# Will this change to a Trainium2 kernel pass its check?

The kernel runs 4 model parts in a row (eva02, gmlpl, whispd, pythia410) on the 8 cores of one Trainium2 chip. It is written with Tile and Bass and kept as a source tree under src/, which a build step joins into one file. The check builds it, runs it in the instruction-level simulator with the race detector on, and compares the outputs with a reference. The source before the change passes.

## The change

~~~diff
--- a/src/common/columns.py
+++ b/src/common/columns.py
@@ -11,6 +11,7 @@
         self.cols = zone.take(f"{prefix}_cols", [128, n], F32)
         self.n, self.bank, self.vectors = n, bank, vectors
         self.scaled = None
+        self.copies = []
     def clear(self, env):
         env.nc.vector.memset(self.rows[:], 0.0)
     def loads(self):
@@ -41,6 +42,10 @@
                 block = self.block(*self.scaled[:2])
                 wait(env.nc.scalar, u)
                 u = s.act(env.nc.scalar.mul(block, block, self.scaled[2]))
+            for tensor, dst, name, n in self.copies:
+                wait(env.nc.scalar, u)
+                u = s.act(env.nc.scalar.copy(dst, self.block(name, n)[:self.widths[name]]))
+                s.keep(u, tensor)
             s.keep(t, ident, self.rows)
             s.keep(u, self.cols)
             return u
--- a/src/eva02/ffn.py
+++ b/src/eva02/ffn.py
@@ -41,8 +41,8 @@
     def statistics(self, i, hid):
         w, s = self.w, self.s
         wait(self.env.nc.vector, hid)
-        st = s.dve(self.env.nc.vector.bn_stats(out=w.hst[:, i, :], in_=w.hid[:, i, :]))
-        s.keep(st, w.hid, w.hst)
+        st = s.dve(self.env.nc.vector.bn_stats(out=w.hst[0][:, i, :], in_=w.hid[:, i, :]))
+        s.keep(st, w.hid, w.hst[0])
         return st
     def multiply(self, i, silu):
         return self.statistics(i, self.product(i, silu))
--- a/src/eva02/own.py
+++ b/src/eva02/own.py
@@ -24,7 +24,7 @@
         wait(nc.scalar, w.ln.read[h])
         copied = s.act(nc.scalar.copy(w.x1[:, ps.cols(h)], ps[h]))
     if pipe:
-        env.fill.put(s, 2, (7, 4))
+        env.fill.put(s, 3, (7, 4))
         pipe.exponential(pipe.round + 1)
         pipe.ahead = True
     done = row_apply_parts(env, s, w.ln, w.xn, w.x1, [t, copied])
@@ -55,22 +55,17 @@
         s.dve(nc.vector.tensor_tensor(out=w.pick[:, b, :n], in0=pick(k, len(slots), i), in1=spread, op=Alu.mult))
     t = s.used[bank] = s.dve(nc.vector.tensor_copy(w.lin[:, rows], lin))
     s.keep(t, w.pick, w.lin, k.ident, k.picks[16][0], *env.arena.homes([bank]))
-def gain_and_bias(env, s, p, k, banks, free):
-    nc, a = env.nc, env.arena
-    wait(nc.vector, free)
-    for i, name in enumerate(("g_hid", "b_hid")):
-        u = s.dve(nc.vector.tensor_copy(p.gbcol[:, :, i], p.cols2.block(name, c.FFK)[:c.FFW, :]))
-    s.keep(u, p.cols2.cols)
-    wait(nc.tensor, u, free, *[s.used.get(bank) for bank in banks])
-    for h, bank in enumerate(banks):
-        for j in range(c.FFK):
-            mm = nc.tensor.matmul(a.bank(bank, 512, 2), lhsT=p.gbcol[:, j, :], rhs=p.wdown[:, j, h * 512:(h + 1) * 512], start=j == 0, stop=j == c.FFK - 1)
-        t = s.pe(mm)
-        wait(nc.scalar, t)
-        u = s.used[bank] = s.act(nc.scalar.copy(p.gbrow[:, h * 512:(h + 1) * 512], a.bank(bank, 512, 2)))
-        s.keep(u, *a.homes([bank]))
+def gain_and_bias(env, p, h, s, bank):
+    nc, cols, ps = env.nc, slice(h * 512, h * 512 + 512), env.arena.bank(bank, 512, 2)
+    for j in range(c.FFK):
+        mm = nc.tensor.matmul(ps, lhsT=p.gbcol[:, j, :], rhs=p.wdown[:, j, cols], start=j == 0, stop=j == c.FFK - 1)
+    t = s.pe(mm)
+    yield
+    wait(nc.scalar, t)
+    u = s.act(nc.scalar.copy(p.gbrow[:, cols], ps))
     s.keep(t, p.gbcol, p.wdown)
     s.keep(u, p.gbrow)
+    return u
 def seed_ffn(env, s, p, k, w, pair, whole):
     eye = k.ident[:32, :32]
     seeds = [(k.ones[:, :32], p.brow[1]), (w.lin[:, :32], p.gb)] + [(eye, high(w.x1)), (eye, w.xo)] * whole
--- a/src/eva02/pieces.py
+++ b/src/eva02/pieces.py
@@ -5,12 +5,12 @@
 class Pieces:
     def __init__(self, env, p, k, w):
         self.env, self.nc, self.p, self.k, self.w, self.last = env, env.nc, p, k, w, w.n - 1
-    def down(self, fill):
+    def turn(self, fill):
         for j in range(c.FFK):
             fill.add(lambda s, bank, j=j: self.turn_hidden(s, bank, (j,), range(self.last)))
-        for i in range(self.last):
-            for h in range(2):
-                fill.add(lambda s, bank, i=i, h=h: self.down_half(s, bank, i, h), needs=i + h == 0)
+    def down(self, fill, i):
+        for h in range(2):
+            fill.add(lambda s, bank, h=h: self.down_half(s, bank, i, h), needs=i + h == 0)
     def gates(self, fill):
         for g in range(2):
             fill.add(lambda s, bank, g=g: self.gate_half(s, bank, g))
@@ -37,8 +37,8 @@
         wait(nc.vector, t, self.made if s is self.section else None)
         u = s.dve(nc.vector.tensor_tensor(out=w.hid[:, i, :], in0=ps, in1=silu[:], op=Alu.mult))
         wait(nc.vector, u)
-        v = s.dve(nc.vector.bn_stats(out=w.hst[:, i, :], in_=w.hid[:, i, :]))
-        s.keep(v, w.hid, w.hst, silu)
+        v = s.dve(nc.vector.bn_stats(out=w.hst[1][:, 0, :], in_=w.hid[:, i, :]))
+        s.keep(v, w.hid, w.hst[1], silu)
         return v
     def turn_hidden(self, s, bank, blocks, slots):
         nc, p, w, n = self.nc, self.p, self.w, len(slots) * 128
--- a/src/eva02/plan.py
+++ b/src/eva02/plan.py
@@ -43,6 +43,7 @@
         env.eva_part_end = {}
         self.w = {w: Wave(env, a["wave_" + w], k, w) for w in c.WAVES}
         self.gbcol = t("e_gbcol", [c.FFW, c.FFK, 2])
+        self.cols2.copies = [(self.gbcol, self.gbcol[:, :, i], n, c.FFK) for i, n in enumerate(("g_hid", "b_hid"))]
         self.gbrow = a["wave_a"].take("e_gbrow", [2, c.D])
         self.gb = a["wave_b"].take("e_gb", [16, c.D])
         self.cols = Columns(env, a["main"], "e", 6, [(n, s("eva02_" + n), 128) for n in ("b_q", "b_k", "b_v")])
@@ -64,7 +65,7 @@
         self.xn = [t(f"e_xn2{i}_{w}", [own, width]) for i in parts]
         self.ln = NormBuffers(zone, f"e_ln2_{w}", own, c.D, k.power)
         self.hid = t(f"e_hid_{w}", [128, n, c.FF])
-        self.hst = t(f"e_hst_{w}", [128, n, STATS], F32)
+        self.hst = [t(f"e_hst{i}_{w}", [128, m, STATS], F32) for i, m in enumerate((2, 1)[:n - 1])]
         self.st_own = t(f"e_st_own_{w}", [own, 8, STATS], F32)
         self.mv = t(f"e_mv_{w}", [own, 3], F32)
         self.diag = t(f"e_diag_{w}", [own, 2, 32])
--- a/src/eva02/steps.py
+++ b/src/eva02/steps.py
@@ -101,17 +101,17 @@
         s.keep(ready[-3:], pairs[2], pairs[3])
         s.keep(ready, p.cols2.cols)
         s.used[6] = ready
-        own.seed_attention(env, s, p, k, wb, pair, ready)
         silu = [g.silu(i) for i in range(2)]
         hid, turned = [], []
         for i in range(2):
             hid.append(g.product(i, silu[i]))
             turned.append(ffn.turn_hidden(env, s, p, k, w, i, (6, 7)[i], hid[i], on_act=i == 1))
+            if i == 0:
+                own.seed_attention(env, s, p, k, wb, pair, ready)
         for i in range(2):
             g.statistics(i, hid[i])
             ffn.down_slot(env, s, p, w, i, i, turned[i], hid[i])
         s.keep(own.sum_attention(env, s, k, wb, pair), pairs[pair])
-        own.gain_and_bias(env, s, p, k, (6, 7), turned)
 def scale(env, k, p, wave, slots, bank, pieces=0):
     with Section(env, f"eva_scale_{wave}") as s:
         env.fill.put(s, pieces)
--- a/src/gmlpl/steps.py
+++ b/src/gmlpl/steps.py
@@ -31,7 +31,7 @@
     with Section(env, "gmlp_mix_a") as s:
         ps_done, mv = shared_stats.collect(env, s, k, w.st_all, w.mv, w.n, 6, c.EPS)
         s.keep(ps_done, pairs[3])
-        env.fill.put(s, 2, (7, 3))
+        env.fill.put(s, 5, (7, 3, 2, 7, 2), hold=True)
         normed = spatial.norm_gate(env, s, p, w, mv)
         mixed = spatial.mix(env, s, p, k, w, (4, 5, 6), normed, ps_done)
         s.keep(mixed, pairs[2], pairs[3], w.u)
--- a/src/schedule.py
+++ b/src/schedule.py
@@ -8,6 +8,7 @@
 from src.common.warm import Fill
 from src.eva02 import config as ec
 from src.eva02 import load as eload
+from src.eva02 import own
 from src.eva02 import steps as eva
 from src.eva02.attention import Pipeline
 from src.eva02.pieces import Pieces as EvaPieces
@@ -46,7 +47,9 @@
     eload.second(env, e, stream)
     eva.project(env, k, e, pipe)
     source = Source(env, w, k, env.fill)
-    source.add_values(env.fill, 2)
+    for h in range(2):
+        env.fill.add(lambda s, bank, h=h: own.gain_and_bias(env, e, h, s, bank))
+    source.add_keys(env.fill)
     eload.third(env, e, stream)
     wload.ffn_weights(env, w, stream)
     with meet(env, "a", ea.land[:]) as m:
@@ -61,21 +64,21 @@
             m.gather(part[:], SPREAD, a=16)
     gload.rows(env, g, stream, after=ea.rows[-1])
     wload.attention_weights(env, w, stream)
-    with meet(env, "b", eb.land[:]) as m:
+    with meet(env, "b", e.gb[:], eb.land[:]) as m:
+        m.gather(e.gbrow[:], whisp.TO_ALL)
         eva.attend(env, pipe)
         m.scatter(eb.part[:], a=16)
+    eva.low(env, e, "a")
     with meet(env, "a", ea.st_own[:], ea.land[:]) as m:
         eva.gate_and_down(env, k, e, 2)
-        m.scatter(ea.hst[:], STATS_TO_OWNERS, a=16)
+        m.scatter(ea.hst[0][:], STATS_TO_OWNERS, a=16)
         m.scatter(ea.part[:], a=16)
-    eva.low(env, e, "a")
-    with meet(env, "b", e.gb[:], eb.rows[0][:]) as m:
-        m.gather(e.gbrow[:], whisp.TO_ALL)
+    env.fill.urge(g.cols.piece(env, k.ident))
+    eva.scale(env, k, e, "a", range(2), 6, pieces=2)
+    eva.seeds(env, k, e, 1)
+    with meet(env, "b", eb.rows[0][:]) as m:
         eva.own_norm(env, k, e, "b", 2)
         m.gather(eb.xn[0][:], SPREAD, a=16)
-    env.fill.urge(g.cols.piece(env, k.ident))
-    eva.scale(env, k, e, "a", range(2), 6, pieces=1)
-    eva.seeds(env, k, e, 1)
     gload.wout(env, g, stream, after=ea.land)
     with meet(env, "a", *[r[:] for r in ga.rows]) as m:
         eva.finish(env, k, e, "a", 1, OwnNorm(env, ga))
@@ -83,7 +86,7 @@
             m.gather(part[:], SPREAD, a=16)
     with meet(env, "b", env.y0[0:2]) as m:
         m.gather(ea.out[:], TO_DRAM, a=16)
-    eva.pieces(env, k, 3)
+    eva.pieces(env, k, 1, warmers=3)
     eva.gate(env, k, e, "b", [0], (0, 2))
     with meet(env, "a", ga.st_all[:]) as m:
         gmlp.project_in(env, k, g, "a")
@@ -95,14 +98,17 @@
     eva.gate(env, k, e, "b", [1], (0, 0))
     down = EvaPieces(env, e, k, eb)
     down.gates(env.fill)
+    down.turn(env.fill)
+    down.down(env.fill, 0)
+    source.add_values(env.fill, 2)
+    down.down(env.fill, 1)
+    source.add_values(env.fill, 4)
+    down.rest(env.fill)
     with meet(env, "a", eb.st_own[0:32], w.land[:, 0, :], eb.st_own[32:48], ga.land[:], w.xb[:], env.y1[0:2], eb.land[:, 0:2, :], w.mg[:]) as m:
-        m.scatter(eb.hst[:, 0:2, :], STATS_TO_OWNERS, a=16)
+        m.scatter(eb.hst[0][:], STATS_TO_OWNERS, a=16)
         gmlp.mix(env, k, g)
-        down.down(env.fill)
-        source.add_values(env.fill, 4)
-        down.rest(env.fill)
         m.scatter(g.part3[:], whisp.TO_OWNERS, a=wc.OWN)
-        m.scatter(eb.hst[:, 2:3, :], STATS_TO_OWNERS, a=16)
+        m.scatter(eb.hst[1][:], STATS_TO_OWNERS, a=16)
         gmlp.partials(env, k, g)
         m.scatter(ga.part[:], a=16)
         whisp.enter_rows(env, k, w, g.bout, 1)
@@ -117,6 +123,7 @@
         eva.store(env, ea)
         pload.keys(env, q, stream, pcache.CHUNKS[:3], after=w.xn)
         m.gather(w.mix[:], STATS)
+    enter = Enter(env, g, k, gb)
     with meet(env, "a", gb.rows[0][:], w.pays[:]) as m:
         norm = OwnNorm(env, gb)
         eva.finish(env, k, e, "b", 2, norm)
@@ -124,8 +131,7 @@
         m.gather(gb.xn[0][:], SPREAD, a=16)
         whisp.cross_attend(env, k, w)
         m.scatter(w.pay[:], "R (S a) n -> S a R n", a=wc.OWN)
-    eva.pieces(env, k, len(env.fill.left), (7, 6))
-    enter = Enter(env, g, k, gb)
+    eva.pieces(env, k, 1)
     wload.output_weights(env, w, stream, "co", after=w.mixt)
     pload.keys(env, q, stream, pcache.CHUNKS[3:])
     pload.down(env, q, stream, 1)
--- a/src/whispd/source.py
+++ b/src/whispd/source.py
@@ -6,9 +6,10 @@
         self.env, self.nc, self.p, self.k = env, env.nc, p, k
         for kt in range(c.KT):
             fill.add(lambda s, bank, kt=kt: self.turn(s, bank, kt))
+        self.left = list(range(c.ST))
+    def add_keys(self, fill):
         for g, halves in ((0, (0,)), (0, (1,)), (1, (0, 1))):
             fill.add(lambda s, bank, g=g, halves=halves: self.keys(s, bank, g, halves), needs=halves == (0,))
-        self.left = list(range(c.ST))
     def add_values(self, fill, n):
         for i in self.left[:n]:
             fill.add(lambda s, bank, i=i: self.values(s, bank, i))
--- a/src/whispd/steps.py
+++ b/src/whispd/steps.py
@@ -16,12 +16,12 @@
     with Section(env, "whisp_norm") as s:
         t = row_norm(env, s, [p.ln[0]], [(p.xb[:], p.xn[:], None)], c.EPS)
         s.keep(t, p.xb, p.xn)
-        env.fill.put(s, 4, (7, 5))
-        warm(env, s, k, 1)
+        env.fill.put(s, 3, (7, 5))
+        warm(env, s, k, 2)
 def self_attend(env, k, p):
     with Section(env, "whisp_self") as s:
         ready = turn(env, s, p, k, p.xn, p.ht, (4, 6), "g_a", "b_a", None)
-        warm(env, s, k, 1)
+        warm(env, s, k, 2)
         s.keep(ready, p.xn)
         prime(env, s, k, Act.Exp)
         keys, queries = self_attention.project(env, s, p, k, ready)
@@ -43,7 +43,7 @@
         ticks = back(env, s, ps, p.mixt, p.wo, None)
         s.keep(ticks[-1], p.mixt, p.wo)
         t = norm_sum(env, s, p.ln[1], ps, ticks, p.hi, p.xn)
-        env.fill.put(s, 2, (7, 5))
+        env.fill.put(s, 3, (7, 5))
         ready = turn(env, s, p, k, p.xn, p.ht, (4, 6), "g_c", "b_c", t)
         warm(env, s, k, 1)
         low = low_part(env, s, ps, p.hi, p.lo)
~~~

## Review

The change reorders fill pieces, splits the hst tile, moves gain_and_bias into fill pieces and moves the gather of gbrow from the own_norm exchange of wave b into the earlier attend exchange. Which order of sections, fills and meets does src/schedule.py hold before the change?

~~~text
$ cat -n src/schedule.py | sed -n '1,80p'
1	from concourse import mybir
2	from concourse.mybir import dt
3	from src.common.constants import Constants
4	from src.common.env import Env
5	from src.common.exchange import SPREAD, STATS, meet
6	from src.common.shared_stats import pattern as stats_of
7	from src.common.stream import Stream
8	from src.common.warm import Fill
9	from src.eva02 import config as ec
10	from src.eva02 import load as eload
11	from src.eva02 import steps as eva
12	from src.eva02.attention import Pipeline
13	from src.eva02.pieces import Pieces as EvaPieces
14	from src.eva02.plan import Plan as EvaPlan
15	from src.gmlpl import config as gc
16	from src.gmlpl import load as gload
17	from src.gmlpl import steps as gmlp
18	from src.gmlpl.enter import OwnNorm
19	from src.gmlpl.output import own_rows
20	from src.gmlpl.pieces import Enter, Pieces as GmlpPieces
21	from src.gmlpl.plan import Plan as GmlpPlan
22	from src.pythia410 import cache as pcache
23	from src.pythia410 import config as pc
24	from src.pythia410 import load as pload
25	from src.pythia410 import steps as pythia
26	from src.pythia410.plan import Plan as PythiaPlan
27	from src.whispd import config as wc
28	from src.whispd import enter as wenter
29	from src.whispd import load as wload
30	from src.whispd import steps as whisp
31	from src.whispd.plan import Plan as WhispPlan
32	from src.whispd.source import Source
33	ZONES = (("const", 1792), ("front", 43520), ("main", 22528), ("wave_a", 33920), ("wave_b", 44288), ("side", 58496), ("link", 8192))
34	ORDERED = {mybir.EngineType.PE, mybir.EngineType.Activation, mybir.EngineType.DVE, mybir.EngineType.Pool}
35	TO_DRAM = "R (b a) d -> S b (R a) d"
36	STATS_TO_OWNERS = "R (S a) b s -> S (b a) R s"
37	def program(env, k, stream, e, g, w, q):
38	    ea, eb, ga, gb = e.w["a"], e.w["b"], g.w["a"], g.w["b"]
39	    pipe = Pipeline(env, e, k, 2)
40	    e.cols2.clear(env)
41	    w.cols.clear(env)
42	    eload.first(env, e, stream)
43	    wload.mask(env, w)
44	    wload.small(env, w, stream, e.cols2.loads())
45	    wload.source(env, w, stream)
46	    eload.second(env, e, stream)
47	    eva.project(env, k, e, pipe)
48	    source = Source(env, w, k, env.fill)
49	    source.add_values(env.fill, 2)
50	    eload.third(env, e, stream)
51	    wload.ffn_weights(env, w, stream)
52	    with meet(env, "a", ea.land[:]) as m:
53	        eva.attend(env, pipe, 4, turn_over=(e.cols2, w.cols))
54	        m.scatter(ea.part[:], a=16)
55	    gload.win(env, g, stream, after=ea.land)
56	    k.select(env)
57	    with meet(env, "a", *[r[:] for r in ea.rows]) as m:
58	        eva.attend(env, pipe, 3)
59	        eva.own_rows(env, k, e, pipe)
60	        for part in ea.xn:
61	            m.gather(part[:], SPREAD, a=16)
62	    gload.rows(env, g, stream, after=ea.rows[-1])
63	    wload.attention_weights(env, w, stream)
64	    with meet(env, "b", eb.land[:]) as m:
65	        eva.attend(env, pipe)
66	        m.scatter(eb.part[:], a=16)
67	    with meet(env, "a", ea.st_own[:], ea.land[:]) as m:
68	        eva.gate_and_down(env, k, e, 2)
69	        m.scatter(ea.hst[:], STATS_TO_OWNERS, a=16)
70	        m.scatter(ea.part[:], a=16)
71	    eva.low(env, e, "a")
72	    with meet(env, "b", e.gb[:], eb.rows[0][:]) as m:
73	        m.gather(e.gbrow[:], whisp.TO_ALL)
74	        eva.own_norm(env, k, e, "b", 2)
75	        m.gather(eb.xn[0][:], SPREAD, a=16)
76	    env.fill.urge(g.cols.piece(env, k.ident))
77	    eva.scale(env, k, e, "a", range(2), 6, pieces=1)
78	    eva.seeds(env, k, e, 1)
79	    gload.wout(env, g, stream, after=ea.land)
80	    with meet(env, "a", *[r[:] for r in ga.rows]) as m:
~~~

Before the change the order is attend b, gate_and_down a, low a, own_norm b, scale a. What follows in the old order from line 80?

~~~text
$ cat -n src/schedule.py | sed -n '80,159p'
80	    with meet(env, "a", *[r[:] for r in ga.rows]) as m:
81	        eva.finish(env, k, e, "a", 1, OwnNorm(env, ga))
82	        for part in ga.xn:
83	            m.gather(part[:], SPREAD, a=16)
84	    with meet(env, "b", env.y0[0:2]) as m:
85	        m.gather(ea.out[:], TO_DRAM, a=16)
86	    eva.pieces(env, k, 3)
87	    eva.gate(env, k, e, "b", [0], (0, 2))
88	    with meet(env, "a", ga.st_all[:]) as m:
89	        gmlp.project_in(env, k, g, "a")
90	        m.gather(ga.st_rows[:], stats_of(ga.st_all))
91	    wenter.residual_rows(env, w)
92	    wload.output_weights(env, w, stream, "o", after=ga.st_all)
93	    pload.down(env, q, stream, 0)
94	    gmlp.project_main(env, k, g, "a")
95	    eva.gate(env, k, e, "b", [1], (0, 0))
96	    down = EvaPieces(env, e, k, eb)
97	    down.gates(env.fill)
98	    with meet(env, "a", eb.st_own[0:32], w.land[:, 0, :], eb.st_own[32:48], ga.land[:], w.xb[:], env.y1[0:2], eb.land[:, 0:2, :], w.mg[:]) as m:
99	        m.scatter(eb.hst[:, 0:2, :], STATS_TO_OWNERS, a=16)
100	        gmlp.mix(env, k, g)
101	        down.down(env.fill)
102	        source.add_values(env.fill, 4)
103	        down.rest(env.fill)
104	        m.scatter(g.part3[:], whisp.TO_OWNERS, a=wc.OWN)
105	        m.scatter(eb.hst[:, 2:3, :], STATS_TO_OWNERS, a=16)
106	        gmlp.partials(env, k, g)
107	        m.scatter(ga.part[:], a=16)
108	        whisp.enter_rows(env, k, w, g.bout, 1)
109	        m.gather(w.y1[:], whisp.TO_ALL)
110	        eva.scale(env, k, e, "b", range(2), 6)
111	        eva.pieces(env, k, 4, (7, 5, 3, 2))
112	        gmlp.finish(env, k, g, "a", ea.out, 1)
113	        m.gather(ga.out[:], TO_DRAM, a=16)
114	        whisp.self_norm(env, k, w)
115	        m.scatter(eb.part[:, 0:2, :], a=16)
116	        whisp.self_attend(env, k, w)
117	        eva.store(env, ea)
118	        pload.keys(env, q, stream, pcache.CHUNKS[:3], after=w.xn)
119	        m.gather(w.mix[:], STATS)
120	    with meet(env, "a", gb.rows[0][:], w.pays[:]) as m:
121	        norm = OwnNorm(env, gb)
122	        eva.finish(env, k, e, "b", 2, norm)
123	        whisp.cross_enter(env, k, w, lambda s: norm.apply(s, eb.out, None))
124	        m.gather(gb.xn[0][:], SPREAD, a=16)
125	        whisp.cross_attend(env, k, w)
126	        m.scatter(w.pay[:], "R (S a) n -> S a R n", a=wc.OWN)
127	    eva.pieces(env, k, len(env.fill.left), (7, 6))
128	    enter = Enter(env, g, k, gb)
129	    wload.output_weights(env, w, stream, "co", after=w.mixt)
130	    pload.keys(env, q, stream, pcache.CHUNKS[3:])
131	    pload.down(env, q, stream, 1)
132	    pload.attention_weights(env, q, stream, after=w.pays)
133	    with meet(env, "a", w.xn[:]) as m:
134	        whisp.join(env, k, w, enter)
135	        m.gather(w.xn2[:], whisp.TO_ALL)
136	    pload.up(env, q, stream, after=w.xn)
137	    pload.values(env, q, stream, 1)
138	    pload.bias_rows(env, q, stream)
139	    gmlp.store(env, ga)
140	    eva.columns(env, k, q.cols)
141	    pythia.turn_keys(env, k, q, pcache.CHUNKS[:3], warmers=3)
142	    with meet(env, "a", gb.st_all[:], w.land[:, 0, :], eb.land[:, 2:3, :], w.y[:]) as m:
143	        m.gather(gb.st_rows[:], stats_of(gb.st_all))
144	        whisp.feed_forward(env, k, w, lambda s: pcache.clear(env, s, q))
145	        m.scatter(w.pd[:], whisp.TO_OWNERS, a=wc.OWN)
146	        m.scatter(eb.part[:, 2:3, :], a=16)
147	        whisp.seed_finish(env, k, w)
148	        gmlp.norm_gate(env, k, g, "b")
149	        pythia.turn_keys(env, k, q, pcache.CHUNKS[3:], (4, 5), (0, 1, 2))
150	        whisp.finish(env, k, w)
151	        m.gather(w.y2own[:], whisp.TO_ALL)
152	    pload.values(env, q, stream, 0, after=w.y)
153	    with meet(env, "b", env.y0[2:5]) as m:
154	        eva.scale(env, k, e, "b", range(2, 3), 6)
155	        eva.finish_rest(env, k, e, 1)
156	        m.gather(eb.out[:], TO_DRAM, a=16)
157	    pcache.tables(env, q)
158	    GmlpPieces(env, g, k, gb).output(env.fill)
159	    eva.pieces(env, k, 3)
~~~

How does Fill in src/common/warm.py hand out pieces, and what do hold, needs, urge and put with too few pieces do?

~~~text
$ cat -n src/common/warm.py | sed -n '1,80p'
1	from src.common.section import wait
2	BANK = 7
3	def warm(env, s, k, n):
4	    if not n:
5	        return None
6	    from_ident = k.ident[:].unsqueeze(1).to_broadcast([128, 4, 128])
7	    wait(env.nc.tensor, s.used.get(BANK))
8	    for _ in range(n):
9	        mm = env.nc.tensor.matmul(env.arena.bank(BANK), lhsT=k.ident[:], rhs=from_ident, start=True, stop=True)
10	    t = s.pe(mm)
11	    s.keep(t, k.ident, *env.arena.homes([BANK]))
12	    return t
13	def prime(env, s, k, func):
14	    wait(env.nc.scalar, s.primed)
15	    s.primed = s.act(env.nc.scalar.activation(out=k.prime[:], in_=k.ones[:, :1], func=func))
16	    s.keep(s.primed, k.prime, k.ones)
17	class Fill:
18	    def __init__(self, env):
19	        self.env, self.first, self.left, self.held = env, [], [], []
20	    def add(self, work, needs=False):
21	        self.left.append((work, needs))
22	    def urge(self, work):
23	        self.first.append((work, False))
24	    def put(self, s, n=1, banks=(BANK,), hold=False):
25	        found = bool(self.first or self.left)
26	        for i in range(min(n, len(self.first) + len(self.left))):
27	            bank = banks[i % len(banks)]
28	            work, needs = (self.first or self.left).pop(0)
29	            self.settle(s, None if needs else bank)
30	            wait(self.env.nc.tensor, *(s.used.values() if needs else [s.used.get(bank)]))
31	            body = work(s, bank)
32	            next(body)
33	            self.held.append((bank, body))
34	            if not hold:
35	                self.settle(s, bank)
36	        return found
37	    def settle(self, s, bank=None):
38	        for held in [h for h in self.held if bank in (None, h[0])]:
39	            self.held.remove(held)
40	            try:
41	                next(held[1])
42	            except StopIteration as stop:
43	                s.used[held[0]] = stop.value
44	                s.keep(stop.value, *self.env.arena.homes([held[0]]))
~~~

The fill shows pieces split into a first half and a later half that settle runs; a held piece keeps its bank past the put. How does src/common/section.py keep the used map and what happens at the end of a section?

~~~text
$ cat -n src/common/section.py | sed -n '1,80p'
1	from collections import namedtuple
2	Tick = namedtuple("Tick", "line n")
3	class Line:
4	    def __init__(self, tc, name, step=1):
5	        self.sem, self.step, self.n = tc.alloc_semaphore(name), step, 0
6	    def mark(self, inst):
7	        inst.then_inc(self.sem, self.step)
8	        self.n += self.step
9	        return Tick(self, self.n)
10	    @property
11	    def now(self):
12	        return Tick(self, self.n)
13	def flat(ticks):
14	    for t in ticks:
15	        if isinstance(t, (list, tuple)) and not isinstance(t, Tick):
16	            yield from flat(t)
17	        elif t is not None:
18	            yield t
19	def wait(engine, *ticks):
20	    top = {}
21	    for t in flat(ticks):
22	        if t.n > top.get(t.line, 0):
23	            top[t.line] = t.n
24	    for line, n in top.items():
25	        engine.wait_ge(line.sem, n)
26	class Section:
27	    def __init__(self, env, name):
28	        self.env, self.name, self.done = env, name, {}
29	        self.lines, self.kept, self.used, self.primed = env.lines, {}, {}, None
30	    def __enter__(self):
31	        for line in self.lines.values():
32	            line.n = 0
33	        self.guard = self.env.tc.tile_critical(name=self.name, done=self.done)
34	        self.guard.__enter__()
35	        return self
36	    def __exit__(self, *error):
37	        if error[0] is None:
38	            self.env.fill.settle(self)
39	            for (_, line), (ap, n) in self.kept.items():
40	                self.done.setdefault((line.sem, n), []).append(ap)
41	            for line in self.lines.values():
42	                if line.n:
43	                    self.done.setdefault((line.sem, line.n), [])
44	        return self.guard.__exit__(*error)
45	    def pe(self, inst):
46	        return self.lines["pe"].mark(inst)
47	    def act(self, inst):
48	        return self.lines["act"].mark(inst)
49	    def dve(self, inst):
50	        return self.lines["dve"].mark(inst)
51	    def pool(self, inst):
52	        return self.lines["pool"].mark(inst)
53	    def now(self, name):
54	        return self.lines[name].now
55	    def keep(self, ticks, *tensors):
56	        for tick in flat([ticks]):
57	            for tensor in tensors:
58	                key = tensor.name, tick.line
59	                if tick.n > self.kept.get(key, (None, 0))[1]:
60	                    self.kept[key] = tensor[:], tick.n
~~~

The section source settles all held pieces at exit. The pipeline is the first to take pieces from the fill. Which banks do its units use in src/eva02/attention.py?

~~~text
$ cat -n src/eva02/attention.py | sed -n '1,80p'
1	from concourse.mybir import AluOpType as Alu
2	from concourse.mybir import ActivationFunctionType as Act
3	from src.common.env import AX
4	from src.common.section import wait
5	from src.common.warm import warm
6	from src.eva02 import config as c
7	HALF = c.TOKENS // 2
8	class Pipeline:
9	    def __init__(self, env, p, k, warmers=0):
10	        self.env, self.nc, self.p, self.k = env, env.nc, p, k
11	        self.warmers = warmers
12	        self.units = [(p.w[w], i, h) for w, slots in c.WAVES.items() for i in range(len(slots)) for h in range(c.HEADS)]
13	        self.n = len(self.units)
14	        self.round, self.turn, self.pair_of, self.ahead = 0, 0, [], False
15	        self.rows, self.last = [], False
16	    def use(self, s):
17	        self.s = s
18	        self.scored, self.top, self.expd, self.normed, self.turned, self.copied, self.valued = ({} for _ in range(7))
19	        self.mixed, self.freed = {}, [None, None]
20	        return self
21	    def take(self):
22	        pair, self.turn = self.turn % 2, self.turn + 1
23	        return pair, self.freed[pair]
24	    def give(self, pair, tick):
25	        self.freed[pair] = tick
26	    def scores(self, u):
27	        w, slot, h = self.units[u]
28	        nc, p, rows = self.nc, self.p, slice(64 * h, 64 * h + 64)
29	        pair, free = self.take()
30	        self.pair_of.append(pair)
31	        ps = self.env.arena.pair(pair, HALF)
32	        wait(nc.tensor, free)
33	        for i in range(2):
34	            mm = nc.tensor.matmul(ps[:, i, :], lhsT=w.q[rows, slot * 128:(slot + 1) * 128], rhs=p.kk[rows, i * HALF:(i + 1) * HALF], start=True, stop=True)
35	        t = self.scored[u] = self.s.pe(mm)
36	        self.s.keep(t, w.q, p.kk, self.env.arena.pairs[pair])
37	    def maximum(self, u):
38	        nc, p, pair = self.nc, self.p, self.pair_of[u]
39	        wait(nc.vector, self.scored.get(u), self.expd.get(u - 2))
40	        t = self.top[u] = self.s.dve(nc.vector.tensor_reduce(out=p.neg[u % 2][:], in_=self.env.arena.pair(pair, HALF), axis=AX.XY, op=Alu.max, negate=True))
41	        self.s.keep(t, p.neg[u % 2], self.env.arena.pairs[pair])
42	    def exponential(self, u):
43	        nc, p, pair, i = self.nc, self.p, self.pair_of[u], u % 2
44	        wait(nc.scalar, self.top.get(u), self.turned.get(u - 2))
45	        t = self.expd[u] = self.s.act(nc.scalar.activation(out=p.p[i][:].rearrange("p (i n) -> p i n", i=2), in_=self.env.arena.pair(pair, HALF), func=Act.Exp, bias=p.neg[i][:], accum_out=p.sum[i][:]))
46	        self.give(pair, t)
47	        self.s.keep(t, p.neg[i], p.p[i], p.sum[i], self.env.arena.pairs[pair])
48	    def normalize(self, u):
49	        nc, p, i = self.nc, self.p, u % 2
50	        wait(nc.vector, self.expd.get(u))
51	        wait(nc.vector, self.s.dve(nc.vector.reciprocal(p.sum[i][:], p.sum[i][:])))
52	        t = self.normed[u] = self.s.dve(nc.vector.tensor_scalar(out=p.p[i][:], in0=p.p[i][:], scalar1=p.sum[i][:], scalar2=None, op0=Alu.mult))
53	        self.s.keep(t, p.p[i], p.sum[i])
54	    def transpose(self, u):
55	        nc, p = self.nc, self.p
56	        pt = self.env.arena.bank16(4 + u % 2, c.TOKENS)
57	        wait(nc.tensor, self.normed.get(u), self.copied.get(u - 2))
58	        for j in range(c.SLOTS):
59	            mm = nc.tensor.transpose(pt[:, j * 128:(j + 1) * 128], p.p[u % 2][:, j * 128:(j + 1) * 128], self.k.ident[:])
60	        t = self.turned[u] = self.s.pe(mm)
61	        self.s.keep(t, p.p[u % 2], self.k.ident, self.env.arena.pairs[2])
62	    def copy(self, u):
63	        nc, p, i = self.nc, self.p, u % 2
64	        pt = self.env.arena.bank16(4 + i, c.TOKENS)
65	        if u % 3 == 0 or self.env.fill.left:
66	            wait(nc.vector, self.turned.get(u), self.valued.get(u - 2))
67	            t = self.s.dve(nc.vector.tensor_copy(p.pt[i][:], pt))
68	        else:
69	            wait(nc.scalar, self.turned.get(u), self.valued.get(u - 2))
70	            t = self.s.act(nc.scalar.copy(p.pt[i][:], pt))
71	        self.copied[u] = t
72	        self.s.keep(t, p.pt[i], self.env.arena.pairs[2])
73	    def values(self, u):
74	        w, slot, h = self.units[u]
75	        nc, p, rows = self.nc, self.p, slice(64 * h, 64 * h + 64)
76	        mix = self.env.arena.bank(6, 128)
77	        wait(nc.tensor, self.copied.get(u), self.mixed.get(u // 2 - 1), self.s.used.get(6))
78	        for j in range(c.SLOTS):
79	            mm = nc.tensor.matmul(mix[rows, :], lhsT=p.v[:, j, rows], rhs=p.pt[u % 2][:, j * 128:(j + 1) * 128], start=j == 0, stop=j == c.SLOTS - 1)
80	        t = self.valued[u] = self.s.pe(mm)
~~~

How many pieces do the rest of the rounds, turn_over and finish put in src/eva02/attention.py, on which banks, and how does turn_over treat cols2?

~~~text
$ cat -n src/eva02/attention.py | sed -n '80,155p'
80	        t = self.valued[u] = self.s.pe(mm)
81	        self.s.keep(t, p.v, p.pt[u % 2], self.env.arena.pairs[3])
82	        if h == 1:
83	            wait(nc.scalar, t)
84	            t = self.mixed[u // 2] = self.s.act(nc.scalar.activation(out=w.mixt[:, slot * 128:(slot + 1) * 128], in_=mix, func=Act.Identity, bias=p.cols("b_v")))
85	            self.s.keep(t, w.mixt, p.cols.cols, self.env.arena.pairs[3])
86	            for half in range(2):
87	                self.rows.append(lambda s, bank, half=half: self.out(s, bank, w, slot, half, u // 2))
88	            if w.name == "a" or self.last:
89	                self.urge_rows()
90	    def urge_rows(self):
91	        while self.rows:
92	            self.env.fill.urge(self.rows.pop(0))
93	    def out(self, s, bank, w, slot, half, i):
94	        nc, p, ps, cols = self.nc, self.p, self.env.arena.bank(bank), slice(half * 512, half * 512 + 512)
95	        wait(nc.tensor, self.mixed.get(i) if s is self.s else None)
96	        t = s.pe(nc.tensor.matmul(ps, lhsT=w.mixt[:, slot * 128:(slot + 1) * 128], rhs=p.wo[:, cols], start=True, stop=True))
97	        yield
98	        on_dve = bank % 2 == 0
99	        wait(nc.vector if on_dve else nc.scalar, t)
100	        u = s.dve(nc.vector.tensor_copy(w.part[:, slot, cols], ps)) if on_dve else s.act(nc.scalar.copy(w.part[:, slot, cols], ps))
101	        s.keep(t, w.mixt, p.wo)
102	        s.keep(u, w.part)
103	        return u
104	    def begin(self, ready, freed):
105	        self.freed = freed
106	        wait(self.nc.tensor, ready)
107	        for u in range(2):
108	            self.scores(u)
109	        for u in range(2):
110	            self.maximum(u)
111	            self.exponential(u)
112	        self.ahead = True
113	    def run(self, rounds):
114	        for _ in range(rounds):
115	            r = self.round
116	            if r + 1 < self.n and not self.ahead:
117	                self.maximum(r + 1)
118	                self.exponential(r + 1)
119	            self.round, self.ahead = r + 1, False
120	            if r + 2 < self.n:
121	                self.scores(r + 2)
122	            self.env.fill.put(self.s) or warm(self.env, self.s, self.k, self.warmers)
123	            if r < self.n:
124	                self.normalize(r)
125	                self.transpose(r)
126	            if 0 <= r - 1 < self.n:
127	                self.copy(r - 1)
128	                self.values(r - 1)
129	    def turn_over(self, columns):
130	        r, self.round = self.round, self.round + 1
131	        self.env.fill.put(self.s)
132	        self.copy(r - 1)
133	        self.values(r - 1)
134	        self.maximum(r + 1)
135	        self.scores(r + 2)
136	        self.env.fill.put(self.s, 2, (7, 6))
137	        warm(self.env, self.s, self.k, 4)
138	        for cols in columns:
139	            self.env.fill.urge(cols.piece(self.env, self.k.ident))
140	        self.exponential(r + 1)
141	        self.env.fill.put(self.s, len(columns), (6, 7))
142	        self.normalize(r)
143	        self.transpose(r)
144	    def finish(self):
145	        self.last = True
146	        self.urge_rows()
147	        self.run(self.n + 1 - self.round)
148	        self.env.fill.put(self.s, len(self.env.fill.first), (7, 6, 1, 0))
~~~

Which waits do seed_attention, sum_attention, norm_attention and scale take in src/eva02/own.py?

~~~text
$ cat -n src/eva02/own.py | sed -n '1,80p'
1	from concourse.mybir import AluOpType as Alu
2	from src.common.arena import BF16
3	from src.common.norm import power, row_apply_parts, row_stats
4	from src.common.own import Halves, add_rows, pick, seed_rows
5	from src.common.section import wait
6	from src.eva02 import config as c
7	def high(x):
8	    return x[:].bitcast(BF16)[:, 1::2]
9	def seed_attention(env, s, p, k, w, pair, free=None):
10	    wait(env.nc.tensor, free)
11	    t = seed_rows(env, s, Halves(env.arena, pair, w.own, 512), [(k.ones[:, :w.own], p.brow[0]), (k.ident[:w.own, :w.own], w.xo)])
12	    s.keep(t, w.xo, p.brow[0], k.ident, k.ones)
13	def sum_attention(env, s, k, w, pair):
14	    ticks = add_rows(env, s, k, Halves(env.arena, pair, w.own, 512), w.land, w.n, 16)
15	    s.keep(ticks[-1], w.land, k.picks[16][0])
16	    return ticks
17	def norm_attention(env, s, k, w, pair, ticks, pipe=None):
18	    nc = env.nc
19	    ps = Halves(env.arena, pair, w.own, 512)
20	    t = row_stats(env, s, w.ln, [(ps[h], ticks[h]) for h in range(2)], c.EPS)
21	    if pipe:
22	        pipe.maximum(pipe.round + 1)
23	    for h in range(2):
24	        wait(nc.scalar, w.ln.read[h])
25	        copied = s.act(nc.scalar.copy(w.x1[:, ps.cols(h)], ps[h]))
26	    if pipe:
27	        env.fill.put(s, 2, (7, 4))
28	        pipe.exponential(pipe.round + 1)
29	        pipe.ahead = True
30	    done = row_apply_parts(env, s, w.ln, w.xn, w.x1, [t, copied])
31	    s.keep(copied, env.arena.pairs[pair])
32	    s.keep(done, w.x1)
33	def low(env, s, w):
34	    t = s.pool(env.nc.gpsimd.tensor_tensor(out=w.xo[:], in0=w.x1[:], in1=high(w.x1), op=Alu.subtract))
35	    s.keep(t, w.x1, w.xo)
36	def scale(env, s, p, k, w, bank, slots):
37	    nc, rows = env.nc, slice(16 * slots.start, 16 * slots.stop)
38	    n = rows.stop - rows.start
39	    mean, r, shift = (w.mv[rows, i:i + 1] for i in range(3))
40	    t = power(env, s, r, c.EPS, k.power[rows], s.dve(nc.vector.bn_aggr(out=w.mv[rows, 0:2], in_=w.st_own[rows])))
41	    s.keep(t, w.st_own, k.power)
42	    wait(nc.vector, t)
43	    s.dve(nc.vector.tensor_scalar(out=w.diag[rows, 0, :n], in0=k.ident[rows, rows], scalar1=r, scalar2=None, op0=Alu.mult))
44	    wait(nc.vector, s.dve(nc.vector.tensor_scalar(out=shift, in0=mean, scalar1=r, scalar2=-1.0, op0=Alu.mult, op1=Alu.mult)))
45	    t = s.dve(nc.vector.tensor_scalar(out=w.diag[rows, 1, :n], in0=k.ident[rows, rows], scalar1=shift, scalar2=None, op0=Alu.mult))
46	    s.keep(t, w.mv)
47	    spread, lin = env.arena.bank(bank, n), env.arena.bank(bank, 64 + n, 16)[:, 64:]
48	    wait(nc.tensor, t, s.used.get(bank))
49	    nc.tensor.matmul(spread, lhsT=k.many[rows, :], rhs=w.diag[rows, 0, :n], start=True, stop=True)
50	    nc.tensor.matmul(lin, lhsT=k.even[rows, :], rhs=w.diag[rows, 1, :n], start=True, stop=False)
51	    t = s.pe(nc.tensor.matmul(lin, lhsT=k.odd[rows, :], rhs=k.ident[rows, rows], start=False, stop=True))
52	    s.keep(t, w.diag, k.many, k.even, k.odd, k.ident)
53	    wait(nc.vector, t)
54	    for i, b in enumerate(slots):
55	        s.dve(nc.vector.tensor_tensor(out=w.pick[:, b, :n], in0=pick(k, len(slots), i), in1=spread, op=Alu.mult))
56	    t = s.used[bank] = s.dve(nc.vector.tensor_copy(w.lin[:, rows], lin))
57	    s.keep(t, w.pick, w.lin, k.ident, k.picks[16][0], *env.arena.homes([bank]))
58	def gain_and_bias(env, s, p, k, banks, free):
59	    nc, a = env.nc, env.arena
60	    wait(nc.vector, free)
61	    for i, name in enumerate(("g_hid", "b_hid")):
62	        u = s.dve(nc.vector.tensor_copy(p.gbcol[:, :, i], p.cols2.block(name, c.FFK)[:c.FFW, :]))
63	    s.keep(u, p.cols2.cols)
64	    wait(nc.tensor, u, free, *[s.used.get(bank) for bank in banks])
65	    for h, bank in enumerate(banks):
66	        for j in range(c.FFK):
67	            mm = nc.tensor.matmul(a.bank(bank, 512, 2), lhsT=p.gbcol[:, j, :], rhs=p.wdown[:, j, h * 512:(h + 1) * 512], start=j == 0, stop=j == c.FFK - 1)
68	        t = s.pe(mm)
69	        wait(nc.scalar, t)
70	        u = s.used[bank] = s.act(nc.scalar.copy(p.gbrow[:, h * 512:(h + 1) * 512], a.bank(bank, 512, 2)))
71	        s.keep(u, *a.homes([bank]))
72	    s.keep(t, p.gbcol, p.wdown)
73	    s.keep(u, p.gbrow)
74	def seed_ffn(env, s, p, k, w, pair, whole):
75	    eye = k.ident[:32, :32]
76	    seeds = [(k.ones[:, :32], p.brow[1]), (w.lin[:, :32], p.gb)] + [(eye, high(w.x1)), (eye, w.xo)] * whole
77	    t = seed_rows(env, s, Halves(env.arena, pair, 32, 512), seeds)
78	    s.keep(t, p.brow[1], w.lin, p.gb, k.ones, env.arena.pairs[pair])
79	    if whole:
80	        s.keep(t, w.x1, w.xo, k.ident)
~~~

With the diff, these lines give the puts up to attend b: in the changed kernel the gain_and_bias pieces come up in the put of norm_attention, before the gather of gbrow. What do gate_half, turn_hidden and down_half in src/eva02/pieces.py read, wait on and keep, and where is made set?

~~~text
$ cat -n src/eva02/pieces.py | sed -n '1,75p'
1	from concourse.mybir import AluOpType as Alu
2	from concourse.mybir import ActivationFunctionType as Act
3	from src.common.section import wait
4	from src.eva02 import config as c
5	class Pieces:
6	    def __init__(self, env, p, k, w):
7	        self.env, self.nc, self.p, self.k, self.w, self.last = env, env.nc, p, k, w, w.n - 1
8	    def down(self, fill):
9	        for j in range(c.FFK):
10	            fill.add(lambda s, bank, j=j: self.turn_hidden(s, bank, (j,), range(self.last)))
11	        for i in range(self.last):
12	            for h in range(2):
13	                fill.add(lambda s, bank, i=i, h=h: self.down_half(s, bank, i, h), needs=i + h == 0)
14	    def gates(self, fill):
15	        for g in range(2):
16	            fill.add(lambda s, bank, g=g: self.gate_half(s, bank, g))
17	    def rest(self, fill):
18	        fill.add(lambda s, bank: self.turn_hidden(s, bank, range(c.FFK), (self.last,)), needs=True)
19	        for h in range(2):
20	            fill.add(lambda s, bank, h=h: self.down_half(s, bank, self.last, h), needs=h == 0)
21	    def gate_half(self, s, bank, g):
22	        nc, p, w, i = self.nc, self.p, self.w, self.last
23	        ps = self.env.arena.bank(bank, c.FF)
24	        nc.tensor.matmul(ps, lhsT=self.k.ones[:], rhs=p.bgu[:, g, :], start=True, stop=False)
25	        for kt in range(c.KT):
26	            mm = nc.tensor.matmul(ps, lhsT=w.ht[:, kt, i * 128:(i + 1) * 128], rhs=p.wgu[:, kt, g, :], start=False, stop=kt == c.KT - 1)
27	        t = s.pe(mm)
28	        s.keep(t, w.ht, p.wgu, p.bgu, self.k.ones)
29	        yield
30	        silu = p.silu[0]
31	        if g == 0:
32	            wait(nc.scalar, t)
33	            u = self.made = s.act(nc.scalar.activation(out=silu[:], in_=ps, func=Act.Silu))
34	            self.section = s
35	            s.keep(u, silu)
36	            return u
37	        wait(nc.vector, t, self.made if s is self.section else None)
38	        u = s.dve(nc.vector.tensor_tensor(out=w.hid[:, i, :], in0=ps, in1=silu[:], op=Alu.mult))
39	        wait(nc.vector, u)
40	        v = s.dve(nc.vector.bn_stats(out=w.hst[:, i, :], in_=w.hid[:, i, :]))
41	        s.keep(v, w.hid, w.hst, silu)
42	        return v
43	    def turn_hidden(self, s, bank, blocks, slots):
44	        nc, p, w, n = self.nc, self.p, self.w, len(slots) * 128
45	        ps = self.env.arena.bank16(bank, len(blocks) * n, c.FFW).rearrange("p (j n) -> p j n", n=n)
46	        for at, j in enumerate(blocks):
47	            for b, i in enumerate(slots):
48	                tr = nc.tensor.transpose(ps[:, at, b * 128:(b + 1) * 128], w.hid[:, i, j * c.FFW:(j + 1) * c.FFW], self.k.ident[:])
49	        t = s.pe(tr)
50	        s.keep(t, w.hid, self.k.ident)
51	        yield
52	        wait(nc.scalar, t)
53	        for at, j in enumerate(blocks):
54	            u = s.act(nc.scalar.activation(out=w.hidt[:, j, slots[0] * 128:slots[0] * 128 + n], in_=ps[:, at, :], func=Act.Identity, scale=p.cols2("g_hid", j)))
55	        s.keep(u, w.hidt, p.cols2.cols)
56	        return u
57	    def down_half(self, s, bank, i, h):
58	        nc, p, w, cols = self.nc, self.p, self.w, slice(h * 512, (h + 1) * 512)
59	        ps = self.env.arena.bank(bank)
60	        for j in range(c.FFK):
61	            mm = nc.tensor.matmul(ps, lhsT=w.hidt[:, j, i * 128:(i + 1) * 128], rhs=p.wdown[:, j, cols], start=j == 0, stop=j == c.FFK - 1)
62	        t = s.pe(mm)
63	        yield
64	        wait(nc.scalar, t)
65	        u = s.act(nc.scalar.copy(w.part[:, i, cols], ps))
66	        s.keep(t, w.hidt, p.wdown)
67	        s.keep(u, w.part)
68	        return u
~~~

The pieces of the down section rest on the order of banks in the mix. Which banks do mix, partials and finish in src/gmlpl/steps.py use, with which waits?

~~~text
$ cat -n src/gmlpl/steps.py | sed -n '1,80p'
1	from concourse.mybir import ActivationFunctionType as Act
2	from src.common import shared_stats
3	from src.common.rows import turn_slots
4	from src.common.section import Section, wait
5	from src.common.warm import prime, warm
6	from src.gmlpl import config as c
7	from src.gmlpl import output, project, spatial
8	def project_in(env, k, p, wave):
9	    w, pairs = p.w[wave], env.arena.pairs
10	    with Section(env, f"gmlp_in_{wave}") as s:
11	        prime(env, s, k, Act.Gelu_apprx_tanh)
12	        v = project.GateHalf(env, s, p, k, w)
13	        ready = turn_slots(env, s, k, w.rows, w.ht, (4, 5, 6), p.cols, "g_a", "b_a", (1, 3, 5), v.block, extra=v.biases)
14	        s.keep(ready, p.cols.cols)
15	        st = v.activate()
16	        spatial.turn_positions(env, s, p, k, (2, 3, 4, 5), ready)
17	        t = shared_stats.turn_out(env, s, k, w.vst, w.st_rows, 6, st, ready)
18	        s.keep(t, pairs[3])
19	def project_main(env, k, p, wave):
20	    with Section(env, f"gmlp_main_{wave}") as s:
21	        spatial.mask_positions(env, s, p)
22	        s.keep(project.main_half(env, s, p, p.w[wave], (2, 3, 4)), *env.arena.pairs[1:3])
23	def norm_gate(env, k, p, wave):
24	    w = p.w[wave]
25	    with Section(env, f"gmlp_norm_{wave}") as s:
26	        done, mv = shared_stats.collect(env, s, k, w.st_all, w.mv, w.n, 6, c.EPS)
27	        s.keep(done, env.arena.pairs[3])
28	        spatial.norm_gate(env, s, p, w, mv)
29	def mix(env, k, p):
30	    w, pairs = p.w["a"], env.arena.pairs
31	    with Section(env, "gmlp_mix_a") as s:
32	        ps_done, mv = shared_stats.collect(env, s, k, w.st_all, w.mv, w.n, 6, c.EPS)
33	        s.keep(ps_done, pairs[3])
34	        env.fill.put(s, 2, (7, 3))
35	        normed = spatial.norm_gate(env, s, p, w, mv)
36	        mixed = spatial.mix(env, s, p, k, w, (4, 5, 6), normed, ps_done)
37	        s.keep(mixed, pairs[2], pairs[3], w.u)
38	        t = output.partial(env, s, p, w, slice(1, 192, 2), 96, 0, p.part3, mixed)
39	        s.keep(t, p.part3)
40	def partials(env, k, p):
41	    w = p.w["a"]
42	    with Section(env, "gmlp_partials_a") as s:
43	        for i in range(w.n):
44	            t = output.partial(env, s, p, w, slice(i * 128, (i + 1) * 128), 128, (2, 0)[i], w.part[:, i, :], [None] * c.CK)
45	            s.keep(t, w.part)
46	def finish(env, k, p, wave, x, pair):
47	    with Section(env, f"gmlp_out_{wave}") as s:
48	        rest = output.own_rows(env, s, p, k, p.w[wave], x, pair)
49	        warm(env, s, k, 2)
50	        rest()
51	def store(env, w):
52	    rows = slice(w.tokens.start, w.tokens.stop)
53	    for cols in (slice(0, 384), slice(384, 768)):
54	        env.nc.sync.dma_start(out=env.outs[1][rows, cols].rearrange("(i p) d -> i p d", p=128), in_=env.y1[w.tiles[0]:w.tiles[-1] + 1, :, cols])
~~~

The queue counts depend on FFK and the sizes of the models. What are the constants in the config files under src/, and how does src/common/arena.py round sizes?

~~~text
$ grep -rnE '^(FF|FFK|FFW|D|T|OWN|STATS|WAVES|PARTS|CH|KT|SRC|COLS|TOKENS|SLOTS|CK)\b.*=|def own_rows|size = |def homes|WAVES =|size \+|hst\b' src
src/gmlpl/config.py:2:D = 768
src/gmlpl/config.py:3:KT = D // 128
src/gmlpl/config.py:4:CH = 384
src/gmlpl/config.py:5:CK = CH // 128
src/gmlpl/config.py:8:TOKENS = 128 * TILES
src/gmlpl/config.py:10:WAVES = {"a": (0, 1), "b": (2, 3)}
src/gmlpl/config.py:11:OWN = 32
src/gmlpl/config.py:12:PARTS = {"a": 2, "b": 1}
src/gmlpl/output.py:22:def own_rows(env, s, p, k, w, x, pair):
src/schedule.py:69:        m.scatter(ea.hst[:], STATS_TO_OWNERS, a=16)
src/schedule.py:99:        m.scatter(eb.hst[:, 0:2, :], STATS_TO_OWNERS, a=16)
src/schedule.py:105:        m.scatter(eb.hst[:, 2:3, :], STATS_TO_OWNERS, a=16)
src/common/norm.py:4:STATS = 6
src/common/arena.py:11:        size = WIDTH[dtype]
src/common/arena.py:14:        size = (size + 31) // 32 * 32
src/common/arena.py:35:    def homes(self, banks):
src/common/exchange.py:5:STATS = "R p f -> S p R f"
src/whispd/config.py:3:D = 768
src/whispd/config.py:4:KT = D // 128
src/whispd/config.py:5:T = 96
src/whispd/config.py:7:OWN = 12
src/whispd/config.py:10:COLS = HEADS * HD
src/whispd/config.py:12:SRC = 768
src/whispd/config.py:14:FF = 384
src/whispd/enter.py:8:def own_rows(env, s, p, k, bias, pair):
src/pythia410/config.py:2:D = 1024
src/pythia410/config.py:3:KT = D // 128
src/pythia410/config.py:5:OWN = 6
src/pythia410/config.py:7:COLS = 128
src/pythia410/config.py:10:FF = 512
src/build.py:13:SRC = Path(__file__).resolve().parent
src/eva02/config.py:2:SLOTS = len(ORDER)
src/eva02/config.py:3:TOKENS = 128 * SLOTS
src/eva02/config.py:4:D = 1024
src/eva02/config.py:5:KT = D // 128
src/eva02/config.py:8:COLS = HEADS * HD
src/eva02/config.py:9:FF = 336
src/eva02/config.py:10:FFK, FFW = 3, 112
src/eva02/config.py:12:PARTS = {"a": 2, "b": 1}
src/eva02/config.py:13:WAVES = {"a": (0, 1), "b": (2, 3, 4)}
(47 lines in all)
~~~

With FFK 3, mix takes two gates and three turns. The held banks 7, 3 and 2 are open: which banks does src/gmlpl/spatial.py use?

~~~text
$ cat -n src/gmlpl/spatial.py | sed -n '1,80p'
1	from concourse.mybir import AluOpType as Alu
2	from src.common.section import wait
3	from src.gmlpl import config as c
4	def turn_positions(env, s, p, k, banks, free=None):
5	    nc = env.nc
6	    done = []
7	    for j in range(c.TILES):
8	        n = (c.TILES - j) * 128
9	        ps = env.arena.bank16(banks[j % len(banks)], n)
10	        wait(nc.tensor, free if j < len(banks) else done[j - len(banks)])
11	        for i in range(j, c.TILES):
12	            tr = nc.tensor.transpose(ps[:, (i - j) * 128:(i - j + 1) * 128], p.wpos[:, i, j * 128:(j + 1) * 128], k.ident[:])
13	        wait(nc.scalar, s.pe(tr))
14	        done.append(s.act(nc.scalar.copy(p.wt[:, j, j * 128:], ps)))
15	        s.keep(done[-1], p.wt, *env.arena.homes([banks[j % len(banks)]]))
16	    s.keep(s.now("pe"), p.wpos, k.ident)
17	def mask_positions(env, s, p):
18	    for j in range(c.TILES):
19	        diag = p.wt[:, j, j * 128:(j + 1) * 128]
20	        t = s.pool(env.nc.gpsimd.affine_select(out=diag, in_=diag, pattern=[[1, 128]], compare_op=Alu.is_ge, fill=0.0, base=0, channel_multiplier=-1))
21	    s.keep(t, p.wt)
22	def norm_gate(env, s, p, w, ready):
23	    nc = env.nc
24	    wait(nc.vector, ready)
25	    out = []
26	    for i, tile in enumerate(w.tiles):
27	        v = p.v[tile][:]
28	        t = s.dve(nc.vector.tensor_scalar(out=v, in0=v, scalar1=w.mv[:, i, 0:1], scalar2=w.mv[:, i, 1:2], op0=Alu.subtract, op1=Alu.mult))
29	        wait(nc.vector, t)
30	        t = s.dve(nc.vector.tensor_tensor(out=v, in0=v, in1=p.gs[:], op=Alu.mult))
31	        wait(nc.vector, t)
32	        out.append(s.dve(nc.vector.tensor_tensor(out=v, in0=v, in1=p.bs[:], op=Alu.add)))
33	        s.keep(out[-1], p.v[tile])
34	    s.keep(out[-1], w.mv, p.gs, p.bs)
35	    return out
36	def mix(env, s, p, k, w, banks, ready, free=None):
37	    nc, a = env.nc, env.arena
38	    t0, t1 = w.tokens.start, w.tokens.stop
39	    last = w.tiles[-1]
40	    wait(nc.tensor, free)
41	    mixed = []
42	    for m in range(c.CK):
43	        nc.tensor.matmul(a.bank(banks[m], t1 - t0), lhsT=k.ones[:], rhs=p.bpos[:, t0:t1], start=True, stop=False)
44	    for m in range(c.CK):
45	        ps = a.bank(banks[m], t1 - t0)
46	        for j in range(last + 1):
47	            lo = max(t0, j * 128)
48	            wait(nc.tensor, ready[j - w.tiles[0]] if j >= w.tiles[0] and m == 0 else None)
49	            mm = nc.tensor.matmul(ps[:, lo - t0:], lhsT=p.v[j][:, m * 128:(m + 1) * 128], rhs=p.wt[:, j, lo:t1], start=False, stop=j == last)
50	        t = s.pe(mm)
51	        wait(nc.vector, t)
52	        mixed.append(s.dve(nc.vector.tensor_tensor(out=w.u[:, m, :], in0=ps, in1=w.u[:, m, :], op=Alu.mult)))
53	    s.keep(t, *p.v[:last + 1], p.wt, p.bpos, k.ones)
54	    return mixed
~~~

Beside the spatial mix, the partial product uses banks in that section. Which banks and engine waits does partial in src/gmlpl/output.py take with argument 0?

~~~text
$ cat -n src/gmlpl/output.py | sed -n '1,40p'
1	from src.common.own import Halves, add_rows, copy_halves, seed_rows
2	from src.common.section import wait
3	from src.gmlpl import config as c
4	def partial(env, s, p, w, tokens, rows, pair, out, ready, free=None):
5	    nc, a = env.nc, env.arena
6	    ps = a.pair(pair, c.D // 2, rows)
7	    wait(nc.tensor, free)
8	    for h in range(2):
9	        for m in range(c.CK):
10	            wait(nc.tensor, ready[m] if h == 0 else None)
11	            mm = nc.tensor.matmul(ps[:, h, :], lhsT=w.u[:, m, tokens], rhs=p.wout[:, m, h * 384:(h + 1) * 384], start=m == 0, stop=m == c.CK - 1)
12	        t = s.pe(mm)
13	        if h:
14	            wait(nc.scalar, t)
15	            y = s.act(nc.scalar.copy(out[:, 384:768], ps[:, 1, :]))
16	        else:
17	            wait(nc.vector, t)
18	            x = s.dve(nc.vector.tensor_copy(out[:, 0:384], ps[:, 0, :]))
19	    s.keep([x, y], a.pairs[pair])
20	    s.keep(t, w.u, p.wout)
21	    return [x, y]
22	def own_rows(env, s, p, k, w, x, pair):
23	    ps = Halves(env.arena, pair, c.OWN, 384)
24	    t = seed_rows(env, s, ps, [(k.ones[:, :c.OWN], p.bout), (k.ident[:c.OWN, :c.OWN], x[:c.OWN, :c.D])])
25	    s.keep(t, p.bout, k.ident, k.ones, x)
26	    def rest():
27	        ticks = add_rows(env, s, k, ps, w.land, w.n, 16)
28	        s.keep(ticks[-1], w.land, k.picks[16][0])
29	        copy_halves(env, s, ps, ticks, w.out)
30	    return rest
~~~

The call in src/gmlpl/steps.py puts spatial.mix on banks 4 to 6 and partial on pair 0. The whole of shared_stats, the stream and Tile's own dependency tracking stay unread.

## Verdict

1. The change writes gbcol in the cols2 piece, makes gain_and_bias two pieces, gathers gbrow before attend b, splits hst, holds five pieces in mix and builds Enter earlier.
2. gbrow: before, the down section wrote it. Now attend and turn_over take three of six turns, attend(3) the other three, and norm_attention's three are both gain_and_bias halves and the first keys piece. Both halves precede the gather; gbcol precedes them.
3. Banks: the halves use 7 and 4. Bank 4 was copied in round 7; bank 5 still holds unit 7 and is untouched.
4. mix: held pieces lie on 3, 7 and 2; spatial.mix uses 4, 5, 6 and partial pair 0. Section exit settles them, and the silu settles before the product that waits for it.
5. Counts: mix takes two gates and three turns, pieces four, self_norm three, so all halves of slots 0 and 1 precede their scatter.
6. Memory: hst rounds to the same 96 bytes in wave b.
7. Weightiest is the earlier gbrow and gb. Tile's dependency tracking and the collective's order were not read and stay open; the kernel likely passes.

Forecast: passes.

## The check

~~~text
tile_stack_eva02_gmlpl_whispd_pythia410.py: 50 modules, 2859 lines
Relative error of output 0 in the simulator: 5.281e-03
Relative error of output 1 in the simulator: 6.379e-03
Relative error of output 2 in the simulator: 7.812e-03
Relative error of output 3 in the simulator: 8.293e-03
1 passed
~~~

## What the pass rests on

The check passed, which agrees with the forecast of passes but does not show why. The count of three in norm_attention puts both gain_and_bias halves ahead of the gather of gbrow; the scale of wave a has pieces=2 in the change. What does the check print when only one half comes first?

In the section eva_own_a the put of three pieces emits both gain_and_bias halves before the schedule emits the gather of gbrow. With a put of one, only columns 0 to 511 of gbrow are written before that gather, and the second half is emitted in the scale section of wave a, after the send. Raising pieces there from 2 to 4 restores the later queue positions. The gather should then read 512 columns that nothing has written.

~~~diff
--- a/src/eva02/own.py
+++ b/src/eva02/own.py
@@ -24,7 +24,7 @@
         wait(nc.scalar, w.ln.read[h])
         copied = s.act(nc.scalar.copy(w.x1[:, ps.cols(h)], ps[h]))
     if pipe:
-        env.fill.put(s, 3, (7, 4))
+        env.fill.put(s, 1, (7, 4))
         pipe.exponential(pipe.round + 1)
         pipe.ahead = True
     done = row_apply_parts(env, s, w.ln, w.xn, w.x1, [t, copied])
--- a/src/schedule.py
+++ b/src/schedule.py
@@ -74,7 +74,7 @@
         m.scatter(ea.hst[0][:], STATS_TO_OWNERS, a=16)
         m.scatter(ea.part[:], a=16)
     env.fill.urge(g.cols.piece(env, k.ident))
-    eva.scale(env, k, e, "a", range(2), 6, pieces=2)
+    eva.scale(env, k, e, "a", range(2), 6, pieces=4)
     eva.seeds(env, k, e, 1)
     with meet(env, "b", eb.rows[0][:]) as m:
         eva.own_norm(env, k, e, "b", 2)
~~~

Bad read: the build should pass, and the simulator should stop at the gather with a message that e_gbrow is uninitialized or potentially in conflict with another tensor in its upper 512 columns.

~~~text
tile_stack_eva02_gmlpl_whispd_pythia410.py: 50 modules, 2859 lines
E   concourse.bass_interp.WorkerFailure: Worker process crashed during simulation: 1 (exit code 1), 4 (exit code 1), 5 (exit code 1), 6 (exit code 1)
E   Worker 1 raised RuntimeError: Attempt to read data for sbuf tensor timed_kernel/e_gbrow_225 (id: 122) accessed memory that's partially uninitialized [len(self.mem_ids) = 274]
E   caused by RuntimeError: in instruction I-1282: OpDebugInfo(OpDebugInfoData { op_name: None, tensorizer_id: None, filename: Some("tile_stack_eva02_gmlpl_whispd_pythia410.py"), lineno: Some(267), bass_funcname: Some("common_exchange__Meeting.send"), kernel_name: Some("test_tile_stack_eva02_gmlpl_whispd_pythia410:timed_kernel"), 
E   (The other workers' errors are in this exception's `raised`, and on stderr.)
1 failed
~~~

## Why

In the changed kernel, `norm_attention` in `src/eva02/own.py` puts three pieces, and the first two are the `gain_and_bias` halves that write `gbrow`. Both are therefore emitted before `src/schedule.py` emits the gather of `gbrow` ahead of attend b. The try bears this out: with that put at one, and `pieces=4` in the scale of wave a, the simulation stopped at an instruction of `Meeting.send` on partially uninitialized `e_gbrow`. That message names no columns, so the missing upper half is inferred from the counts. The runs do not isolate the held banks in `mix`, the split `hst`, the earlier `Enter` or the other moved counts. In these runs the kernels that passed had both halves of `gbrow` emitted before its gather, and the one that failed had one half emitted after it.

Read before the verdict: src/schedule.py:1-80, src/schedule.py:80-159, src/common/warm.py:1-80, src/common/section.py:1-80, src/eva02/attention.py:1-80, src/eva02/attention.py:80-155, src/eva02/own.py:1-80, src/eva02/pieces.py:1-75, src/gmlpl/steps.py:1-80, src/gmlpl/spatial.py:1-80, src/gmlpl/output.py:1-40.
